# Will this change to a Trainium2 kernel pass its check?

The kernel runs 3 model parts in a row (unet, mamba780, pythia1b) on the 8 cores of one Trainium2 chip. It is written with Tile and Bass and kept as a source tree under src/, which a build step joins into one file. The check builds it, runs it in the instruction-level simulator with the race detector on, and compares the outputs with a reference. The source before the change passes.

## The change

~~~diff
--- a/src/common/order.py
+++ b/src/common/order.py
@@ -38,9 +38,12 @@
     def open(self, name):
         counts = self.sets[self.turn % SETS]
         self.turn += 1
-        done, s = {}, Section(counts)
+        done, s, nc = {}, Section(counts), self.tc.nc
         with self.tc.tile_critical(name=name, done=done):
             yield s
+            for c, engine in zip(counts, (nc.tensor, nc.scalar, nc.vector, nc.gpsimd)):
+                if c.n in c.early and c.tensors:
+                    c.up(engine.nop())
             for c in counts:
                 for n, tensors in sorted({**c.early, **({c.n: c.early.get(c.n, []) + c.tensors} if c.n else {})}.items()):
                     done[(c.sem, n)] = views(tensors)
--- a/src/mamba/prep.py
+++ b/src/mamba/prep.py
@@ -42,19 +42,20 @@
                         line.up(V.tensor_scalar(out=h[:, t, :], in0=src, scalar1=gain, scalar2=None, op0=ALU.mult))
                     else:
                         line.up(A.activation(out=h[:, t, :], in_=src, func=ACT.Copy, scale=gain))
-                    line.done(h)
+            if b >= 3:
+                line.done(h)
         s.pool.hold(V)
         for i in range(3):
             s.dve.hold(T, s.dve.up(V.tensor_scalar(out=dg[:, i, :], in0=a["eye"][:, :], scalar1=rs[:, i : i + 1], scalar2=None, op0=ALU.mult)))
             ins = T.matmul(a.bank[SCALE][:, 128 * i : 128 * i + 128], lhsT=a["ones32"][:, :], rhs=dg[:, i, :], start=True, stop=True)
         s.pe.hold(V, s.pe.up(ins))
         s.dve.up(V.tensor_copy(out=R[:, :], in_=a.bank[SCALE][:, 0:POS]))
+        s.dve.done(R, rs)
         s.pe.hold(V, kept)
         tail = a.half(RES)[:, 0:320].rearrange("p (c t) -> p c t", t=32)
         s.dve.up(V.tensor_copy(out=res[:, 0:10, :], in_=tail[:, :, 8:32]))
         s.dve.up(V.tensor_copy(out=res[:, 10:12, :], in_=tail[:, 0:2, 8:32]))
-        s.pool.owns(rs)
-        s.dve.owns(R, dg, rs, res, a["eye"], junk, ss)
+        s.dve.owns(dg, res, a["eye"], junk, ss)
         s.pe.owns(dg, a["ones32"])
         s.all_own(*y0, col, ident, *a.bank[0:7])
 def wrap(k):
--- a/src/mamba/rows.py
+++ b/src/mamba/rows.py
@@ -30,5 +30,6 @@
             s.dve.up(V.scalar_tensor_tensor(
                 out=y1s[:, i, :], in0=total[:, i, :], scalar=tot[:, 24 + i : 25 + i], in1=y0[:, bass.ds(pid * GROUP, GROUP)], op0=ALU.mult, op1=ALU.add))
             s.dve.owns(y0)
-        s.dve.owns(tot, total, y1s)
+        s.dve.done(y1s)
+        s.dve.owns(tot, total)
 
--- a/src/mamba/tail.py
+++ b/src/mamba/tail.py
@@ -25,8 +25,8 @@
         s.pe.hold(V, s.pe.up(ins))
         s.dve.up(V.tensor_copy(out=pay[:, 0:N], in_=bank[:, 0:N]))
         s.dve.up(V.tensor_copy(out=squares(pay[:, :]), in_=bank[:, N : N + SQ]))
+        s.dve.done(pay)
         s.pe.owns(y2, yg, wo, ones)
-        s.dve.owns(pay)
         s.all_own(bank)
 def finish(k, fill):
     nc, a = k.nc, k.arena
@@ -51,7 +51,8 @@
         s.dve.up(V.tensor_tensor(out=xp[:, 0:12, :], in0=mid[:, :, :], in1=res[:, :, :], op=ALU.add))
         s.dve.chain(V)
         s.dve.up(V.tensor_copy(out=xp[:, 12:16, :], in_=xp[:, 0:4, :]))
+        s.dve.done(xp)
         s.pe.owns(a["ident"])
-        s.dve.owns(xp, mid, res)
+        s.dve.owns(mid, res)
         s.all_own(pays, tot, bank)
 
--- a/src/pythia/attend.py
+++ b/src/pythia/attend.py
@@ -56,8 +56,9 @@
         s.dve.chain(V)
         s.pe.hold(V, mixed)
         up(V.tensor_tensor(out=mix[:, :, :], in0=t[:, :, :], in1=out[:, 0 : PART * B].rearrange("p (n b) -> p n b", b=B), op=ALU.add))
+        s.dve.done(mix)
         fill(s, 2)
         s.pe.owns(q, keys, v, a["one"], a["eye"], ident, ones)
-        s.dve.owns(q, key, a["py.vn"], t, mix, ident)
+        s.dve.owns(q, key, a["py.vn"], t, ident)
         s.all_own(kq, sT, nm, tot, e, p, pT, dg, score, line, turned, new, out)
 
--- a/src/pythia/finish.py
+++ b/src/pythia/finish.py
@@ -20,9 +20,10 @@
             e, line = (A, s.act) if h else (V, s.dve)
             s.pe.hold(e, done)
             line.up((A.copy if h else V.tensor_copy)(out=rows[:, 1024 * h : 1024 * h + 1024], in_=half[0:B, :]))
+            line.done(rows)
         s.pe.owns(ident, every)
-        s.act.owns(rows, a.bank[TURN[1]])
-        s.dve.owns(rows, a["py.xb"], a.bank[TURN[0]])
+        s.act.owns(a.bank[TURN[1]])
+        s.dve.owns(a["py.xb"], a.bank[TURN[0]])
         s.pe.owns(*(a.bank[b] for b in TURN))
         s.all_own(y, bank)
 
--- a/src/pythia/mlp.py
+++ b/src/pythia/mlp.py
@@ -21,9 +21,10 @@
         s.dve.up(V.tensor_tensor(out=pre[:, :, :], in0=bank[:, 0 : UP * B].rearrange("p (n b) -> p n b", b=B), in1=bias, op=ALU.add))
         s.dve.hold(A)
         s.act.up(A.activation(out=hid[:, :, :], in_=pre[:, :, :], func=ACT.Gelu_apprx_tanh))
+        s.act.done(hid)
         s.pe.owns(w, hm, bank)
         s.dve.owns(pre, bank, a["py.col"])
-        s.act.owns(pre, hid)
+        s.act.owns(pre)
 def outputs(k):
     nc, a = k.nc, k.arena
     T, V, mix, hid, wo, wd, part = nc.tensor, nc.vector, a["py.mix"], a["py.hid"], a["py.wo"], [a["py.wdown0"], a["py.wdown1"]], a["py.part"]
@@ -37,6 +38,7 @@
                 ins = T.matmul(out, lhsT=wo[:, t, cols], rhs=mix[:, t, :], start=False, stop=t == PART - 1)
         s.pe.hold(V, s.pe.up(ins))
         s.dve.up(V.tensor_copy(out=part[:, :, :].rearrange("p n b -> p (n b)"), in_=bank[:, 0 : IN * B]))
+        s.dve.done(part)
         s.pe.owns(mix, hid, wo, *wd, bank)
-        s.dve.owns(part, bank)
+        s.dve.owns(bank)
 
--- a/src/pythia/norm.py
+++ b/src/pythia/norm.py
@@ -37,14 +37,16 @@
         s.pool.up(P.tensor_tensor(out=cm[:, :, :], in0=c[:, :, :], in1=over("g_m"), op=ALU.mult))
         s.pool.chain(P)
         s.pool.up(P.tensor_tensor(out=hm[:, :, :], in0=cm[:, :, :], in1=over("b_m"), op=ALU.add))
+        s.pool.done(hm)
         s.dve.chain(V)
         up(V.tensor_tensor(out=xb[:, :, :], in0=c[:, :, :], in1=over("g_a"), op=ALU.mult))
         s.dve.chain(V)
         up(V.tensor_tensor(out=ha[:, :, :], in0=xb[:, :, :], in1=over("b_a"), op=ALU.add))
+        s.dve.done(ha)
         s.pe.owns(xp, x2, ones, bank)
         s.act.owns(var, bank)
-        s.pool.owns(col, c, cm, hm)
-        s.dve.owns(xp, x2, mean, var, c, xb, ha, col, bank)
+        s.pool.owns(col, c, cm)
+        s.dve.owns(xp, x2, mean, var, c, xb, col, bank)
 def residual(k):
     nc, a = k.nc, k.arena
     P, xb, col = nc.gpsimd, a["py.xb"], a["py.col"]
--- a/src/pythia/qkv.py
+++ b/src/pythia/qkv.py
@@ -24,16 +24,18 @@
         turned = s.pe.up(T.matmul(a.bank[ROPE[0]][:, 0:B], lhsT=rope[:, :], rhs=q[:, 0, :], start=True, stop=True))
         s.pe.hold(A, turned)
         s.act.up(A.copy(out=q[:, 0, :], in_=a.bank[ROPE[0]][:, 0:B]))
+        s.act.done(q)
         s.dve.hold(T)
         turned = s.pe.up(T.matmul(a.bank[ROPE[1]][:, 0:B], lhsT=rope[:, :], rhs=key[:, 0, :], start=True, stop=True))
         s.pe.hold(V, turned)
         s.dve.up(V.tensor_copy(out=key[:, 0, :], in_=a.bank[ROPE[1]][:, 0:B]))
+        s.dve.done(key)
         s.pe.hold(V, project(a["py.wv"], VAL))
         for n in range(PART):
             bias = at("b_v")[0] + n
             s.dve.up(V.tensor_scalar(out=vn[:, n, :], in0=a.bank[VAL][:, B * n : B * n + B], scalar1=col[:, bias : bias + 1], scalar2=None, op0=ALU.add))
         s.pe.owns(ha, a["py.wq"], a["py.wk"], a["py.wv"], rope)
-        s.act.owns(a["py.bq"], q, a.bank[Q], a.bank[ROPE[0]])
-        s.dve.owns(col, key, vn, a.bank[K], a.bank[VAL], a.bank[ROPE[1]])
-        s.pe.owns(q, key, *(a.bank[b] for b in (Q, K, VAL) + ROPE))
+        s.act.owns(a["py.bq"], a.bank[Q], a.bank[ROPE[0]])
+        s.dve.owns(col, vn, a.bank[K], a.bank[VAL], a.bank[ROPE[1]])
+        s.pe.owns(*(a.bank[b] for b in (Q, K, VAL) + ROPE))
 
~~~

## Review

The diff adds a nop increment in open of src/common/order.py and swaps several owns for done calls. In that file: what do done, owns, up, early, tensors and open do with counts, and how many sets of semaphores rotate?

~~~text
$ cat -n src/common/order.py | sed -n '1,80p'
1	from contextlib import contextmanager
2	SETS = 6
3	LINES = ("pe", "act", "dve", "pool", "aux")
4	def views(tensors):
5	    return [t[:] for t in {t.name: t for t in tensors}.values()]
6	class Count:
7	    def __init__(self, tc, name):
8	        self.sem, self.n, self.tensors, self.early = tc.alloc_semaphore(name), 0, [], {}
9	    def up(self, ins, by=1):
10	        ins.then_inc(self.sem, by)
11	        self.n += by
12	        return self.n
13	    def hold(self, engine, n=None):
14	        n = self.n if n is None else n
15	        if n > 0:
16	            engine.wait_ge(self.sem, n)
17	    def owns(self, *tensors):
18	        self.tensors += tensors
19	    def done(self, *tensors):
20	        self.early.setdefault(self.n, []).extend(tensors)
21	    def chain(self, engine):
22	        self.hold(engine)
23	class Section:
24	    def __init__(self, counts):
25	        for c in counts:
26	            c.n, c.tensors, c.early = 0, [], {}
27	        self.pe, self.act, self.dve, self.pool, self.aux = counts
28	        self.rows, self.values, self.sums = [], [], []
29	    def all_own(self, *tensors):
30	        for c in (self.pe, self.act, self.dve, self.pool, self.aux):
31	            if c.n:
32	                c.owns(*tensors)
33	class Sections:
34	    def __init__(self, tc):
35	        self.tc, self.turn = tc, 0
36	        self.sets = [[Count(tc, f"{line}{i}") for line in LINES] for i in range(SETS)]
37	    @contextmanager
38	    def open(self, name):
39	        counts = self.sets[self.turn % SETS]
40	        self.turn += 1
41	        done, s = {}, Section(counts)
42	        with self.tc.tile_critical(name=name, done=done):
43	            yield s
44	            for c in counts:
45	                for n, tensors in sorted({**c.early, **({c.n: c.early.get(c.n, []) + c.tensors} if c.n else {})}.items()):
46	                    done[(c.sem, n)] = views(tensors)
~~~

Lines 17-20 and 44-46 showed owns publishing tensors at the final count and done at the current count; line 36 makes six sets. From the src/mamba/prep.py hunk: which engines are behind line, what does moving done(h) under b >= 3 release, and are rs, R and h touched after their done?

~~~text
$ cat -n src/mamba/prep.py | sed -n '1,80p'
1	from concourse import mybir
2	from src.common.norm import rsqrt
3	from src.mamba.config import CH, EPS, POS
4	from src.mamba.plan import G_A
5	ALU = mybir.AluOpType
6	ACT = mybir.ActivationFunctionType
7	RES, SCALE = 5, 6
8	CUT = 768
9	def run(k):
10	    nc, a = k.nc, k.arena
11	    T, A, V = nc.tensor, nc.scalar, nc.vector
12	    y0, h, ss, rs, R, dg, junk, col, res, ident = [a[f"y0.{i}"] for i in range(3)], *(a["ma." + n] for n in ("h", "ss", "rs", "R", "dg", "junk", "col", "res")), a["ident"]
13	    with k.sections.open("ma.prep") as s:
14	        for i in range(3):
15	            s.act.chain(A)
16	            s.act.up(A.activation(out=junk[:, 0:CUT], in_=y0[i][:, 0:CUT], func=ACT.Square, accum_out=ss[:, i, 0:1]))
17	            s.act.chain(A)
18	            s.act.up(A.activation(out=junk[:, 0:256], in_=y0[i][:, 0:256], func=ACT.Square, accum_out=ss[:, i, 1:2]))
19	            x = y0[i][:, CUT:1280]
20	            s.dve.chain(V)
21	            s.dve.up(V.scalar_tensor_tensor(out=junk[:, CUT:1280], in0=x, scalar=1.0, in1=x, op0=ALU.mult, op1=ALU.mult, accum_out=ss[:, i, 2:3]))
22	            for c in range(10):
23	                at = 384 * (c % 2) + 128 * i
24	                ins = T.transpose(out=a.half(c // 2)[:, at : at + 128], in_=y0[i][:, 128 * c : 128 * c + 128], identity=ident[:, :])
25	        turned = s.pe.up(ins)
26	        for c in range(10):
27	            ins = T.transpose(out=a.half(RES)[:, 32 * c : 32 * c + 32], in_=y0[2][96:128, 128 * c : 128 * c + 128], identity=ident[96:128, 96:128])
28	        kept = s.pe.up(ins)
29	        s.act.hold(V)
30	        s.dve.chain(V)
31	        s.dve.up(V.tensor_reduce(out=rs[:, :], in_=ss[:, :, :], axis=mybir.AxisListType.X, op=ALU.add))
32	        s.dve.hold(nc.gpsimd)
33	        rsqrt(k, s, rs[:, :], rs[:, :], EPS, 1.0 / CH)
34	        for b in (0, 1, 2, 3, 4):
35	            e, line = (V, s.dve) if b % 2 else (A, s.act)
36	            s.pe.hold(e, turned)
37	            for c in (2 * b, 2 * b + 1):
38	                src = a.half(b)[:, 384 * (c % 2) : 384 * (c % 2) + POS]
39	                for t in (c, c + 10) if c < 2 else (c,):
40	                    gain = col[:, G_A + t : G_A + t + 1]
41	                    if b % 2:
42	                        line.up(V.tensor_scalar(out=h[:, t, :], in0=src, scalar1=gain, scalar2=None, op0=ALU.mult))
43	                    else:
44	                        line.up(A.activation(out=h[:, t, :], in_=src, func=ACT.Copy, scale=gain))
45	                    line.done(h)
46	        s.pool.hold(V)
47	        for i in range(3):
48	            s.dve.hold(T, s.dve.up(V.tensor_scalar(out=dg[:, i, :], in0=a["eye"][:, :], scalar1=rs[:, i : i + 1], scalar2=None, op0=ALU.mult)))
49	            ins = T.matmul(a.bank[SCALE][:, 128 * i : 128 * i + 128], lhsT=a["ones32"][:, :], rhs=dg[:, i, :], start=True, stop=True)
50	        s.pe.hold(V, s.pe.up(ins))
51	        s.dve.up(V.tensor_copy(out=R[:, :], in_=a.bank[SCALE][:, 0:POS]))
52	        s.pe.hold(V, kept)
53	        tail = a.half(RES)[:, 0:320].rearrange("p (c t) -> p c t", t=32)
54	        s.dve.up(V.tensor_copy(out=res[:, 0:10, :], in_=tail[:, :, 8:32]))
55	        s.dve.up(V.tensor_copy(out=res[:, 10:12, :], in_=tail[:, 0:2, 8:32]))
56	        s.pool.owns(rs)
57	        s.dve.owns(R, dg, rs, res, a["eye"], junk, ss)
58	        s.pe.owns(dg, a["ones32"])
59	        s.all_own(*y0, col, ident, *a.bank[0:7])
60	def wrap(k):
61	    with k.sections.open("ma.wrap") as s:
62	        for i in range(3):
63	            y0 = k.arena[f"y0.{i}"]
64	            s.pool.up(k.nc.gpsimd.tensor_copy(out=y0[:, 1280:1536], in_=y0[:, 0:256]))
65	            s.pool.owns(y0)
~~~

Prep lines 34-45 showed line alternating between dve for odd b and act for even b, so b 3 and 4 publish h once on each; after the diff's done, R gains no later access in the section. What does tile_critical do with the done dictionary named in order.py line 42, and in which library file?

~~~text
$ grep -rnE 'tile_critical|\bdone\b.*(dict|sem)|critical_done|done=' lib/concourse
(library or docs, not printed)
~~~

The search pointed to the tile_critical stub at lib/concourse/tile_rust.pyi lines 849-854, where done maps a semaphore and value to access patterns. Which accesses does a done entry cover, must each touched tensor appear at one value or at several, and when are the section semaphores cleared?

~~~text
$ cat -n lib/concourse/tile_rust.pyi | sed -n '845,922p'
(library or docs, not printed)
~~~

The stub printed a signature and no semantics, so coverage and clearing remain open. The docs directory is the other place for tile_critical: what do its pages say about done entries and repeated tensors?

~~~text
$ grep -rnE 'tile_critical|done=|`done`' docs
(library or docs, not printed)
~~~

The search pointed to docs/trainium-docs/programming-models/02-tile.md lines 118-160, the critical sections page; line 147 there says that a tile listed at more than one value needs every one of them, and that values count from entry. What further rules apply to final values?

~~~text
$ cat -n docs/trainium-docs/programming-models/02-tile.md | sed -n '116,178p'
(library or docs, not printed)
~~~

Lines 118-178 showed that Tile holds code after the section, where it depends on how the body used a listed tile, until that tile's value is reached, and item 1 demands true values; hazards now are a nop increment that reaches the last done count early, a tensor touched after its done, and a lost count. From engine.nop in the diff: does a nop's increment wait for the engine's earlier work?

~~~text
$ grep -rnE '\bnop\(|`nop`|[Nn]op.*(complet|drain|retire|increment|order|pipeline)|increments? .*(out of order|overtake|before an earlier)' docs
(library or docs, not printed)
~~~

The search in docs pointed to memories/02-psum.md lines 212-214, whose text says that a nop runs on the sequencer and, unless strict ordering is forced, waits just for dispatch of earlier instructions, so its increment may overtake them. Does lib's nop do anything that orders it, and how does the race detector treat sequencer increments?

~~~text
$ grep -rnE 'def nop\(|semaphore race|[Ss]em(aphore)?_?[Rr]ace|sequencer.*increment|increment.*sequencer' lib/concourse
(library or docs, not printed)
~~~

The search pointed to the nop declaration at bass_primitives_rust.pyi line 174 and to the detector stub race_detector.pyi with SemaphoreRace at line 42; the lines showed neither nop's order nor the rule. What does the detector stub say about increments and waits, and sequencer events?

~~~text
$ cat -n lib/concourse/race_detector.pyi | sed -n '1,80p'
(library or docs, not printed)
~~~

The nop declaration's order is still open, as is the difference between a data race and a semaphore race in the detector. From the engine.nop call in the diff and the detector names found: where do the docs say what the detector reports for increments that overtake?

~~~text
$ grep -rnE 'SemaphoreRace|semaphore race|race detector.*(semaphore|increment|wait)|(semaphore|increment).*race detector' docs
(library or docs, not printed)
~~~

The detector stub named SemaphoreRace as a class without its rule, and the docs search did not state it either. The nop declaration at bass_primitives_rust.pyi line 174 is the next place: does nop have an argument, default or comment that orders it after the engine's earlier instructions?

~~~text
$ cat -n lib/concourse/bass_primitives_rust.pyi | sed -n '150,205p'
(library or docs, not printed)
~~~

The stub lists nop with hint, cycle_cnt and nofuse, and shows no ordering argument, so the docs page decides. The earlier search cut lines 210-214 of memories/02-psum.md short: how may the nop increment pass earlier work, and what does the simulator report?

~~~text
$ cat -n docs/trainium-docs/memories/02-psum.md | sed -n '204,218p'
(library or docs, not printed)
~~~

Lines 208-214 of memories/02-psum.md answered it: nop runs on the sequencer and, unless strict ordering is forced, waits for dispatch of earlier instructions, not their completion, so its increment is no completion signal; those lines did not show what the detector reports for it. Question for the check: does the added nop increment on a shared semaphore reach the last done value ahead of the real producer?

## Verdict

1. The change moves tiles (R, rs, y1s, pay, xp, mix, rows, hid, part, hm, ha, q, key) from owns to done, keeps done(h) for b 3 and 4 alone and, in src/common/order.py, adds engine.nop() with an increment on each pe, act, dve or pool line where the last done count equals the final count and owned tensors remain.
2. Before, lines 9-12 and 44-46 of order.py gave each line increments attached to the instructions passed to up, and the final value published its tensors with the last of them.
3. Now a line that meets this condition gets n+1 increments in place of n. The nop follows directly on the same engine with no hold. In src/pythia/mlp.py, act.done(hid) follows the Gelu, the last act increment, and owns(pre) keeps tensors non-empty, so the nop fires. The norm hunk does the same for hm and ha.
4. Unless strict ordering is forced, the nop, which runs on the sequencer, waits for dispatch of earlier instructions, not for completion. With n-1 real increments landed, its increment can reach n, and Tile's wait for (sem, n) passes while the producer writes. Inside a section Tile does not order one body instruction after another. This risk weighs most and likely fires: two different increments can meet the wait.
5. Lost count: up also raises c.n, so the listed maximum is met; closed.
6. Early release in prep: lines 34-45 leave h unwritten after b 3 and 4, lines 47-51 put R and rs before done; closed there. Other files' later accesses were not opened, so that hazard stays open. The detector's exact label was not read; a semaphore race is likely.

Forecast: semaphore race.

## The check

~~~text
tile_stack_unet_mamba780_pythia1b.py: 43 modules, 1683 lines
E   concourse.bass_interp.WorkerRaceCondition: Worker process crashed during simulation: 1 (exit code 1), 2 (exit code 1), 3 (exit code 1), 4 (exit code 1), 5 (exit code 1), 6 (exit code 1), 7 (exit code 1), 8 (exit code 1)
E   Worker 1 raised bass_rust.SemaphoreRace: Activation (I-413) increments semaphore 117:act3 from 4 to 5 and is not ordered after Pool (I-4595)'s wait for it >= 1, which can be met by Activation (I-409) (incremented it to 1) and also by this update: on hardware the wait may pass after either.
E   (The other workers' errors are in this exception's `raised`, and on stderr.)
1 failed
~~~

## Finding the cause

The output answered that an Activation increment of act3 from 4 to 5, I-413, can meet Pool I-4595's wait for at least 1, a SemaphoreRace. check.log is to show whether I-413 is the added nop, with a source line, and which other semaphores the other workers named.

~~~text
$ grep -rnE 'SemaphoreRace|RaceCondition|I-413|I-409|I-4595|order\.py|norm\.py|prep\.py|qkv\.py' check.log
29:bass_rust.SemaphoreRace: Activation (I-413) increments semaphore 117:act3 from 4 to 5 and is not ordered after Pool (I-4595)'s wait for it >= 1, which can be met by Activation (I-409) (incremented it to 1) and also by this update: on hardware the wait may pass after either.
43:bass_rust.SemaphoreRace: Activation (I-413) increments semaphore 117:act3 from 4 to 5 and is not ordered after Pool (I-4595)'s wait for it >= 1, which can be met by Activation (I-409) (incremented it to 1) and also by this update: on hardware the wait may pass after either.
57:bass_rust.SemaphoreRace: Activation (I-413) increments semaphore 117:act3 from 4 to 5 and is not ordered after Pool (I-4595)'s wait for it >= 1, which can be met by Activation (I-409) (incremented it to 1) and also by this update: on hardware the wait may pass after either.
71:bass_rust.SemaphoreRace: Activation (I-413) increments semaphore 117:act3 from 4 to 5 and is not ordered after Pool (I-4595)'s wait for it >= 1, which can be met by Activation (I-409) (incremented it to 1) and also by this update: on hardware the wait may pass after either.
85:bass_rust.SemaphoreRace: Activation (I-413) increments semaphore 117:act3 from 4 to 5 and is not ordered after Pool (I-4595)'s wait for it >= 1, which can be met by Activation (I-409) (incremented it to 1) and also by this update: on hardware the wait may pass after either.
99:bass_rust.SemaphoreRace: Activation (I-413) increments semaphore 117:act3 from 4 to 5 and is not ordered after Pool (I-4595)'s wait for it >= 1, which can be met by Activation (I-409) (incremented it to 1) and also by this update: on hardware the wait may pass after either.
113:bass_rust.SemaphoreRace: Activation (I-413) increments semaphore 117:act3 from 4 to 5 and is not ordered after Pool (I-4595)'s wait for it >= 1, which can be met by Activation (I-409) (incremented it to 1) and also by this update: on hardware the wait may pass after either.
127:bass_rust.SemaphoreRace: Activation (I-413) increments semaphore 117:act3 from 4 to 5 and is not ordered after Pool (I-4595)'s wait for it >= 1, which can be met by Activation (I-409) (incremented it to 1) and also by this update: on hardware the wait may pass after either.
141:E   concourse.bass_interp.WorkerRaceCondition: Worker process crashed during simulation: 1 (exit code 1), 2 (exit code 1), 3 (exit code 1), 4 (exit code 1), 5 (exit code 1), 6 (exit code 1), 7 (exit code 1), 8 (exit code 1)
142:E   Worker 1 raised bass_rust.SemaphoreRace: Activation (I-413) increments semaphore 117:act3 from 4 to 5 and is not ordered after Pool (I-4595)'s wait for it >= 1, which can be met by Activation (I-409) (incremented it to 1) and also by this update: on hardware the wait may pass after either.
~~~

From the diff's done calls: which places in the whole of src/ use done or act.up?

~~~text
$ grep -rnE '\.done\(|\.act\.up\(|act\.owns|act\.hold|SETS|sections\.open' src
src/mamba/mix.py:9:    s.act.hold(T, soft[m])
src/mamba/mix.py:36:    s.act.hold(V, gated[m])
src/mamba/mix.py:39:    s.act.up(A.activation(out=yg[:, m, :], in_=y[:, m, :], func=mybir.ActivationFunctionType.Copy, scale=col[:, G_O + m : G_O + m + 1]))
src/mamba/tail.py:16:    with k.sections.open("ma.partial") as s:
src/mamba/tail.py:28:        s.dve.done(pay)
src/mamba/tail.py:35:    with k.sections.open("ma.finish") as s:
src/mamba/tail.py:44:        s.act.hold(V)
src/mamba/tail.py:54:        s.dve.done(xp)
src/mamba/decay.py:19:    s.act.hold(V, s.act.up(nc.scalar.activation(out=flat, in_=flat, func=ACT.Softplus)))
src/mamba/decay.py:59:        s.act.hold(T, spent[h - 2])
src/mamba/decay.py:71:        n = s.act.up(A.activation(out=a["ma.fade"][:, h, SEG[i] : SEG[i + 1]], in_=src, func=ACT.Exp, bias=a["ma.nrun"][:, i, h : h + 1], scale=1.0))
src/mamba/project.py:13:    with k.sections.open("ma.project") as s:
src/mamba/project.py:35:            soft[m] = s.act.up(A.activation(out=uc[:, m, :], in_=acc[:, m, :], func=ACT.Silu))
src/mamba/project.py:40:            gated[m] = s.act.up(A.activation(out=sg[:, m, :], in_=sg[:, m, :], func=ACT.Silu))
src/mamba/project.py:42:            s.act.hold(T, soft[GET])
src/mamba/project.py:44:            s.act.hold(T, spent[-1])
src/mamba/project.py:67:        s.pe.done(wu)
src/mamba/project.py:91:        s.act.owns(col)
src/mamba/setup.py:10:    with k.sections.open("ma.heads") as s:
src/mamba/setup.py:16:        s.act.up(nc.scalar.activation(out=na[:, :], in_=per[:, 0:6], func=ACT.Exp))
src/mamba/setup.py:21:        s.act.hold(nc.vector)
src/mamba/setup.py:25:        s.act.owns(per, na)
src/mamba/setup.py:27:    with k.sections.open("ma.blank") as s:
src/mamba/rows.py:15:            s.act.hold(T, freed[at - RING])
src/mamba/rows.py:19:        freed.append(s.act.up(A.copy(out=part[:, 2 * n : 2 * n + 2, i, :], in_=bank[:, 0:384].rearrange("p (s c) -> p s c", c=GROUP))))
src/mamba/rows.py:20:        s.act.owns(bank)
src/mamba/rows.py:22:    s.pe.done(yg, wo)
src/mamba/rows.py:23:    s.act.done(part)
src/mamba/rows.py:27:    with k.sections.open("ma.y1") as s:
src/mamba/rows.py:33:        s.dve.done(y1s)
src/mamba/prep.py:13:    with k.sections.open("ma.prep") as s:
src/mamba/prep.py:16:            s.act.up(A.activation(out=junk[:, 0:CUT], in_=y0[i][:, 0:CUT], func=ACT.Square, accum_out=ss[:, i, 0:1]))
src/mamba/prep.py:18:            s.act.up(A.activation(out=junk[:, 0:256], in_=y0[i][:, 0:256], func=ACT.Square, accum_out=ss[:, i, 1:2]))
src/mamba/prep.py:29:        s.act.hold(V)
src/mamba/prep.py:46:                line.done(h)
src/mamba/prep.py:53:        s.dve.done(R, rs)
src/mamba/prep.py:62:    with k.sections.open("ma.wrap") as s:
src/pythia/norm.py:15:    with k.sections.open("py.norm") as s:
src/pythia/norm.py:34:        s.act.hold(V, scaled)
src/pythia/norm.py:40:        s.pool.done(hm)
(104 lines in all)
~~~

check.log gave the same message for the eight workers and no source line for I-413; the grep list was cut at src/pythia/norm.py line 40. The diff places act.done(q) in src/pythia/qkv.py: how many act increments does that section make?

~~~text
$ cat -n src/pythia/qkv.py | sed -n '1,42p'
1	from concourse import mybir
2	from src.pythia.config import B, IN, PART, SCALE
3	from src.pythia.plan import at
4	ALU = mybir.AluOpType
5	ACT = mybir.ActivationFunctionType
6	Q, K, VAL, ROPE = 0, 1, 2, (3, 4)
7	def run(k):
8	    nc, a = k.nc, k.arena
9	    T, A, V, ha, q, key, vn, rope, col = nc.tensor, nc.scalar, nc.vector, a["py.ha"], a["py.q"], a["py.k"], a["py.vn"], a["rope"], a["py.col"]
10	    with k.sections.open("py.qkv") as s:
11	        def project(w, bank):
12	            for n in range(PART):
13	                for t in range(IN):
14	                    ins = T.matmul(a.bank[bank][:, B * n : B * n + B], lhsT=w[:, t, 128 * n : 128 * n + 128], rhs=ha[:, t, :], start=t == 0, stop=t == IN - 1)
15	            return s.pe.up(ins)
16	        s.pe.hold(A, project(a["py.wq"], Q))
17	        for n in range(PART):
18	            s.act.up(A.activation(out=q[:, n, :], in_=a.bank[Q][:, B * n : B * n + B], func=ACT.Identity, bias=a["py.bq"][:, n : n + 1], scale=SCALE))
19	        s.pe.hold(V, project(a["py.wk"], K))
20	        for n in range(PART):
21	            bias = at("b_k")[0] + n
22	            s.dve.up(V.tensor_scalar(out=key[:, n, :], in0=a.bank[K][:, B * n : B * n + B], scalar1=col[:, bias : bias + 1], scalar2=None, op0=ALU.add))
23	        s.act.hold(T)
24	        turned = s.pe.up(T.matmul(a.bank[ROPE[0]][:, 0:B], lhsT=rope[:, :], rhs=q[:, 0, :], start=True, stop=True))
25	        s.pe.hold(A, turned)
26	        s.act.up(A.copy(out=q[:, 0, :], in_=a.bank[ROPE[0]][:, 0:B]))
27	        s.act.done(q)
28	        s.dve.hold(T)
29	        turned = s.pe.up(T.matmul(a.bank[ROPE[1]][:, 0:B], lhsT=rope[:, :], rhs=key[:, 0, :], start=True, stop=True))
30	        s.pe.hold(V, turned)
31	        s.dve.up(V.tensor_copy(out=key[:, 0, :], in_=a.bank[ROPE[1]][:, 0:B]))
32	        s.dve.done(key)
33	        s.pe.hold(V, project(a["py.wv"], VAL))
34	        for n in range(PART):
35	            bias = at("b_v")[0] + n
36	            s.dve.up(V.tensor_scalar(out=vn[:, n, :], in0=a.bank[VAL][:, B * n : B * n + B], scalar1=col[:, bias : bias + 1], scalar2=None, op0=ALU.add))
37	        s.pe.owns(ha, a["py.wq"], a["py.wk"], a["py.wv"], rope)
38	        s.act.owns(a["py.bq"], a.bank[Q], a.bank[ROPE[0]])
39	        s.dve.owns(col, vn, a.bank[K], a.bank[VAL], a.bank[ROPE[1]])
40	        s.pe.owns(*(a.bank[b] for b in (Q, K, VAL) + ROPE))
~~~

From the cut grep: in src/pythia, which lines open sections, and where else do act counts and done calls occur?

~~~text
$ grep -rnE '\.done\(|act\.(up|hold|chain)|sections\.open|s\.act\b' src/pythia
src/pythia/norm.py:15:    with k.sections.open("py.norm") as s:
src/pythia/norm.py:32:        scaled = s.act.n
src/pythia/norm.py:34:        s.act.hold(V, scaled)
src/pythia/norm.py:40:        s.pool.done(hm)
src/pythia/norm.py:45:        s.dve.done(ha)
src/pythia/norm.py:47:        s.act.owns(var, bank)
src/pythia/norm.py:54:    with k.sections.open("py.residual") as s:
src/pythia/mlp.py:23:        s.act.up(A.activation(out=hid[:, :, :], in_=pre[:, :, :], func=ACT.Gelu_apprx_tanh))
src/pythia/mlp.py:24:        s.act.done(hid)
src/pythia/mlp.py:27:        s.act.owns(pre)
src/pythia/mlp.py:32:    with k.sections.open("py.outputs") as s:
src/pythia/mlp.py:41:        s.dve.done(part)
src/pythia/setup.py:8:    with k.sections.open("py.blank") as s:
src/pythia/setup.py:18:    with k.sections.open("py.rope") as s:
src/pythia/setup.py:32:    with k.sections.open(f"py.keys{first}") as s:
src/pythia/setup.py:35:            line, e = (s.act, A) if even else (s.dve, V)
src/pythia/setup.py:46:        s.act.owns(keys, a.bank[RING[0]])
src/pythia/finish.py:8:    with k.sections.open("py.finish") as s:
src/pythia/finish.py:20:            e, line = (A, s.act) if h else (V, s.dve)
src/pythia/finish.py:23:            line.done(rows)
src/pythia/finish.py:25:        s.act.owns(a.bank[TURN[1]])
src/pythia/attend.py:13:    with k.sections.open("py.attend") as s:
src/pythia/attend.py:33:        s.act.up(A.activation(out=e[:, :], in_=row, func=ACT.Exp, bias=nm[:, 0:1], scale=1.0, accum_out=tot[:, 0:1]))
src/pythia/attend.py:35:        s.act.hold(V)
src/pythia/attend.py:59:        s.dve.done(mix)
src/pythia/qkv.py:10:    with k.sections.open("py.qkv") as s:
src/pythia/qkv.py:18:            s.act.up(A.activation(out=q[:, n, :], in_=a.bank[Q][:, B * n : B * n + B], func=ACT.Identity, bias=a["py.bq"][:, n : n + 1], scale=SCALE))
src/pythia/qkv.py:23:        s.act.hold(T)
src/pythia/qkv.py:26:        s.act.up(A.copy(out=q[:, 0, :], in_=a.bank[ROPE[0]][:, 0:B]))
src/pythia/qkv.py:27:        s.act.done(q)
src/pythia/qkv.py:32:        s.dve.done(key)
src/pythia/qkv.py:38:        s.act.owns(a["py.bq"], a.bank[Q], a.bank[ROPE[0]])
~~~

Set 3 is chosen by the order in which sections are opened, as order.py line 39 printed. From those lines: where in src are the section functions called, and does any line's increment come from a DMA?

~~~text
$ grep -rnE '(prep|norm|qkv|attend|mlp|finish|setup|project|rows|tail|decay)\.[a-z_]+\(|\.up\((nc\.sync|.*dma)|s\.aux' src
src/mamba/layer.py:6:    prep.run(k)
src/mamba/layer.py:7:    setup.blank(k)
src/mamba/layer.py:9:    project.run(k)
src/mamba/layer.py:12:    tail.partial(k)
src/mamba/layer.py:15:    prep.wrap(k)
src/mamba/layer.py:16:    tail.finish(k, lambda s: rows.partial(k, s, 0, 12))
src/mamba/layer.py:23:    rows.finish(k, k.vpid)
src/mamba/project.py:55:        ready = decay.steps(k, s)
src/mamba/project.py:58:        ready = decay.sums(k, s, ready)
src/mamba/project.py:61:        decay.spread(k, s, 0, ready, spent)
src/mamba/project.py:62:        decay.spread(k, s, 1, ready, spent)
src/mamba/project.py:64:        decay.spread(k, s, 2, ready, spent)
src/mamba/project.py:65:        decay.spread(k, s, 3, ready, spent)
src/mamba/project.py:68:        decay.spread(k, s, 4, ready, spent)
src/mamba/project.py:69:        decay.spread(k, s, 5, ready, spent)
src/pythia/layer.py:4:    norm.run(k, fill)
src/pythia/layer.py:6:    qkv.run(k)
src/pythia/layer.py:8:    attend.run(k, lambda s, part: mlp.hidden(k, s, part))
src/pythia/layer.py:11:    mlp.outputs(k)
src/pythia/layer.py:13:    norm.residual(k)
src/pythia/layer.py:15:    finish.run(k)
src/schedule.py:30:    unet_setup.pads(k)
src/schedule.py:31:    pythia_setup.blank(k)
src/schedule.py:41:    unet_setup.spread(k, 7, 0, 3)
src/schedule.py:48:    unet_setup.columns(k)
src/schedule.py:49:    unet_setup.spread(k, 6, 3, 4)
src/schedule.py:50:    mamba_setup.vectors(k, 6)
src/schedule.py:53:    unet_setup.cut(k)
src/schedule.py:54:    pythia_setup.vectors(k, 6)
src/schedule.py:63:    pythia_setup.turn_keys(k, 0, 6)
src/unet/layer.py:10:    norm.first(k, k.arena["un.x"], 0)
src/unet/layer.py:22:    attend.run(k, both(k, 0))
src/unet/conv.py:19:            norm.turn(k, s, y, i)
src/unet/conv.py:36:        norm.apply(k, s, which, n, silu)
src/unet/attend.py:16:        ready = qkv.run(k, s, H)
src/unet/attend.py:25:                s.aux.hold(T)
src/unet/qkv.py:34:    s.aux.up(A.dma_start(out=q3[:, :], in_=kq3[64:128, bass.ds(k.apid % 2 * 256, 256)]), 16)
src/unet/qkv.py:44:    s.aux.owns(kq3, q3)
~~~

The qkv lines showed PART plus 1 act increments, PART unprinted, and the calls showed norm.first and attend.run in src/unet/layer.py; aux gets a DMA increment at src/unet/qkv.py line 34. Do src/unet files publish tensors through done on the act line, so that the new loop adds a nop there as well?

~~~text
$ grep -rnE '\.done\(|sections\.open|act\.up|act\.owns|pool\.hold|act\.hold\(P|hold\(nc\.gpsimd|hold\(P' src/unet
src/unet/norm.py:36:    dve.hold(P)
src/unet/norm.py:40:    s.pool.hold(V)
src/unet/norm.py:51:                s.act.up(nc.scalar.activation(out=out, in_=src, func=func, bias=B[:, j : j + 1], scale=A[:, j : j + 1]))
src/unet/norm.py:52:                s.act.done(hs)
src/unet/norm.py:56:                dve.done(hs)
src/unet/norm.py:62:    with k.sections.open("un.norm1") as s:
src/unet/setup.py:5:    with k.sections.open("un.pads") as s:
src/unet/setup.py:15:    with k.sections.open("un.columns") as s:
src/unet/setup.py:25:    with k.sections.open("un.spread") as s:
src/unet/setup.py:40:    with k.sections.open("un.cut") as s:
src/unet/conv.py:10:    with k.sections.open(name) as s:
src/unet/attend.py:14:    with k.sections.open("un.attend") as s:
src/unet/attend.py:35:            raised[u] = s.act.up(A.activation(out=p[:, u % 3, :], in_=bank[SCORE[u % 3]][:, :], func=ACT.Exp, bias=nmax[:, u : u + 1], scale=1.0, accum_out=total[:, u : u + 1]))
src/unet/attend.py:50:            copied[u] = s.act.up(A.copy(out=pT[:, u % 3, :], in_=half[:, 0:512]))
src/unet/attend.py:72:            s.dve.done(out)
src/unet/attend.py:89:        s.act.owns(qT, kq3)
src/unet/qkv.py:32:    s.act.up(A.activation(out=kq3[64:128, :], in_=KQ3[64:128, :], func=ACT.Identity, bias=col[64:128, 2:3], scale=EOF_SCALE))
src/unet/qkv.py:38:    n = s.act.up(A.activation(out=qT[:, :], in_=QT[:, :], func=ACT.Identity, bias=col[:, 1:2], scale=EOF_SCALE))
src/unet/qkv.py:39:    third = s.act.up(A.activation(out=kq3[0:64, :], in_=KQ3[0:64, :], func=ACT.Identity, bias=col[0:64, 2:3], scale=1.0))
src/unet/qkv.py:43:    s.act.owns(col)
src/unet/out.py:7:    with k.sections.open("un.out") as s:
src/unet/out.py:19:            s.dve.done(a[f"un.y0s{i}"])
~~~

The diff also adds done(pay) and done(xp) in src/mamba/tail.py, whose line 44 touches the act line: does each of the tail sections write or read those tiles after done?

~~~text
$ cat -n src/mamba/tail.py | sed -n '12,60p'
12	def partial(k):
13	    nc, a = k.nc, k.arena
14	    T, V, y2, yg, wo, ones, pay = nc.tensor, nc.vector, a["ma.y2"], a["ma.yg"], a["ma.wo"], a["ones"], a["ma.pay"]
15	    bank, last = a.bank[PART], slice(POS - TAIL, POS)
16	    with k.sections.open("ma.partial") as s:
17	        for m in range(VAL):
18	            T.matmul(bank[:, N : N + TAIL], lhsT=ones[:, :], rhs=y2[:, m, last], start=m == 0, stop=m == VAL - 1)
19	        for i in range(3):
20	            for m in range(VAL):
21	                T.matmul(bank[:, N + TAIL + i : N + TAIL + i + 1], lhsT=y2[:, m, 128 * i : 128 * i + 128], rhs=ones[:, 0:1], start=m == 0, stop=m == VAL - 1)
22	        for n in range(12):
23	            for m in range(VAL):
24	                ins = T.matmul(bank[:, TAIL * n : TAIL * n + TAIL], lhsT=wo[:, m, 128 * n : 128 * n + 128], rhs=yg[:, m, last], start=m == 0, stop=m == VAL - 1)
25	        s.pe.hold(V, s.pe.up(ins))
26	        s.dve.up(V.tensor_copy(out=pay[:, 0:N], in_=bank[:, 0:N]))
27	        s.dve.up(V.tensor_copy(out=squares(pay[:, :]), in_=bank[:, N : N + SQ]))
28	        s.dve.done(pay)
29	        s.pe.owns(y2, yg, wo, ones)
30	        s.all_own(bank)
31	def finish(k, fill):
32	    nc, a = k.nc, k.arena
33	    T, V, pays, tot, xp, res = nc.tensor, nc.vector, a["ma.pays"], a["ma.tot"], a["xp"], a["ma.res"]
34	    bank = a.bank[SUM]
35	    with k.sections.open("ma.finish") as s:
36	        fill(s)
37	        preload(k, LOGS)
38	        for r in range(8):
39	            ins = T.matmul(bank[:, 0:N], lhsT=a["ident"][:, :], rhs=pays[:, r, 0:N], start=r == 0, stop=r == 7)
40	        s.pe.up(ins)
41	        s.dve.up(V.tensor_reduce(out=tot[:, :], in_=squares(pays[:, :, :]).rearrange("p r c -> p c r"), axis=mybir.AxisListType.X, op=ALU.add))
42	        s.dve.hold(nc.scalar)
43	        rsqrt_act(k, s, tot[:, :], tot[:, :], 1.0 / INNER)
44	        s.act.hold(V)
45	        s.pe.hold(V)
46	        sums = bank[:, 0:N].rearrange("p (n t) -> p n t", t=TAIL)
47	        scale = tot[:, 0:TAIL].unsqueeze(1).to_broadcast([128, 12, TAIL])
48	        mid = a["ma.mid"]
49	        s.dve.up(V.tensor_tensor(out=mid[:, :, :], in0=sums, in1=scale, op=ALU.mult))
50	        s.dve.chain(V)
51	        s.dve.up(V.tensor_tensor(out=xp[:, 0:12, :], in0=mid[:, :, :], in1=res[:, :, :], op=ALU.add))
52	        s.dve.chain(V)
53	        s.dve.up(V.tensor_copy(out=xp[:, 12:16, :], in_=xp[:, 0:4, :]))
54	        s.dve.done(xp)
55	        s.pe.owns(a["ident"])
56	        s.dve.owns(mid, res)
57	        s.all_own(pays, tot, bank)
~~~

The diff adds done(mix) in src/pythia/attend.py before fill(s, 2), and layer.py line 8 passes mlp.hidden as fill: does anything read or write mix after its done?

~~~text
$ cat -n src/pythia/attend.py | sed -n '10,64p'
10	    q, key, keys, v = a["py.q"], a["py.k"], a["py.keys"], a["py.v"]
11	    kq, sT, nm, tot, e, p, pT, dg, t, mix = (a["py." + n] for n in ("kq", "sT", "nm", "tot", "e", "p", "pT", "dg", "t", "mix"))
12	    score, line, turned, new, out = (a.bank[b] for b in (SCORE, LINE, TURN, NEW, MIX))
13	    with k.sections.open("py.attend") as s:
14	        preload(k, LOGS)
15	        up = s.dve.up
16	        up(V.tensor_tensor(out=kq[:, :, :], in0=q[:, :, :], in1=key[:, :, :], op=ALU.mult))
17	        for b in range(B):
18	            for n in range(PART):
19	                ins = T.matmul(score[:, b : b + 1], lhsT=keys[:, n, b, :], rhs=q[:, n, b : b + 1], start=n == 0, stop=n == PART - 1)
20	        scored = s.pe.up(ins)
21	        s.dve.hold(T)
22	        for n in range(PART):
23	            ins = T.matmul(line[0:B, PAST : PAST + 1], lhsT=kq[:, n, :], rhs=a["one"][:, :], start=n == 0, stop=n == PART - 1)
24	        s.pe.up(ins)
25	        s.pe.hold(V, scored)
26	        copied = up(V.tensor_copy(out=sT[:, :], in_=score[:, 0:B]))
27	        fill(s, 0)
28	        s.dve.hold(T, copied)
29	        lined = s.pe.up(T.transpose(out=line[0:B, 0:PAST], in_=sT[:, :], identity=a["eye"][:, :]))
30	        s.pe.hold(V, lined)
31	        row = line[0:B, 0 : PAST + 1]
32	        s.dve.hold(A, up(V.tensor_reduce(out=nm[:, :], in_=row, axis=mybir.AxisListType.X, op=ALU.max, negate=True)))
33	        s.act.up(A.activation(out=e[:, :], in_=row, func=ACT.Exp, bias=nm[:, 0:1], scale=1.0, accum_out=tot[:, 0:1]))
34	        preload(k, GELU)
35	        s.act.hold(V)
36	        up(V.reciprocal(out=tot[:, :], in_=tot[:, :]))
37	        s.dve.chain(V)
38	        weighed = up(V.tensor_scalar(out=p[:, :], in0=e[:, :], scalar1=tot[:, 0:1], scalar2=None, op0=ALU.mult))
39	        s.dve.chain(V)
40	        diagonal = up(V.tensor_scalar(out=dg[:, :], in0=ident[0:B, 0:B], scalar1=e[:, PAST : PAST + 1], scalar2=tot[:, 0:1], op0=ALU.mult, op1=ALU.mult))
41	        fill(s, 1)
42	        s.dve.hold(T, weighed)
43	        half = a.half(TURN)[:, 0:B]
44	        back = s.pe.up(T.transpose(out=half, in_=p[:, 0:PAST], identity=ident[0:B, 0:B]))
45	        s.dve.hold(T, diagonal)
46	        own = s.pe.up(T.matmul(new[:, 0:B], lhsT=ones[0:B, 0:128], rhs=dg[:, :], start=True, stop=True))
47	        s.pe.hold(V, back)
48	        s.dve.hold(T, up(V.tensor_copy(out=pT[:, :], in_=half)))
49	        for b in range(B):
50	            for n in range(PART):
51	                ins = T.matmul(out[:, B * n + b : B * n + b + 1], lhsT=v[:, b, 128 * n : 128 * n + 128], rhs=pT[:, b : b + 1], start=True, stop=True)
52	        mixed = s.pe.up(ins)
53	        s.pe.hold(V, own)
54	        share = new[:, 0:B].unsqueeze(1).to_broadcast([128, PART, B])
55	        up(V.tensor_tensor(out=t[:, :, :], in0=a["py.vn"][:, :, :], in1=share, op=ALU.mult))
56	        s.dve.chain(V)
57	        s.pe.hold(V, mixed)
58	        up(V.tensor_tensor(out=mix[:, :, :], in0=t[:, :, :], in1=out[:, 0 : PART * B].rearrange("p (n b) -> p n b", b=B), op=ALU.add))
59	        s.dve.done(mix)
60	        fill(s, 2)
61	        s.pe.owns(q, keys, v, a["one"], a["eye"], ident, ones)
62	        s.dve.owns(q, key, a["py.vn"], t, ident)
63	        s.all_own(kq, sT, nm, tot, e, p, pT, dg, score, line, turned, new, out)
~~~

In attend.py, fill(s, 2) follows done(mix) and its body was not opened; tail.py lines 28-30 and 54-57 showed no access to pay or xp after done; src/unet/norm.py lines 51-52 showed act.done(hs) after act.up. Does a hold on the line's own count before the nop remove the overtaking?

The message names Activation I-413, which raises act3 from 4 to 5, and Pool I-4595's wait for at least 1, which I-409 or I-413 can meet. I-413 is likely the nop that the change adds to open in src/common/order.py through c.up(engine.nop()): src/unet/norm.py lines 51-52 raise act and call act.done(hs), so a final count can be an early one there. The nop runs on the sequencer, which, unless strict ordering is forced, waits for dispatch of the earlier activations and not for their completion. Its increment can therefore land while the count is still 0 and make it 1 before I-409 completes, so the wait passes early. Lines with increments on engine instructions alone did not allow that.

~~~diff
--- a/src/common/order.py
+++ b/src/common/order.py
@@ -43,6 +43,7 @@
             yield s
             for c, engine in zip(counts, (nc.tensor, nc.scalar, nc.vector, nc.gpsimd)):
                 if c.n in c.early and c.tensors:
+                    c.hold(engine)
                     c.up(engine.nop())
             for c in counts:
                 for n, tensors in sorted({**c.early, **({c.n: c.early.get(c.n, []) + c.tensors} if c.n else {})}.items()):
~~~

The nop's engine will wait for its line's full count first, so the nop's increment follows each real one, and the report on act3 should go away. The check likely passes; other accesses after an early done, such as in fill(s, 2), remain the open risk.

~~~text
tile_stack_unet_mamba780_pythia1b.py: 43 modules, 1684 lines
Relative error of output 0 in the simulator: 3.511e-03
Relative error of output 1 in the simulator: 5.358e-03
Relative error of output 2 in the simulator: 5.969e-03
1 passed
~~~

## Why

In src/common/order.py the change adds `c.up(engine.nop())` to a pe, act, dve or pool line that owns tensors and whose final count is also a `done` count. docs/trainium-docs/memories/02-psum.md says that, unless strict ordering is forced, the sequencer runs a nop once prior instructions are dispatched, complete or not. The failing run raised SemaphoreRace: Pool I-4595's wait for act3 >= 1 can be met by I-409 or by I-413, which takes act3 from 4 to 5. Adding only `c.hold(engine)` before the nop made the check pass, which bears this out. The message gives no source line: I-413 is likely this nop. In these runs the trailing nop's increment failed without a wait for its line's earlier count and held with one; the source before, without that nop, passed.

Read before the verdict: src/common/order.py:1-80, src/mamba/prep.py:1-80, lib/concourse/tile_rust.pyi:845-922, docs/trainium-docs/programming-models/02-tile.md:116-178, lib/concourse/race_detector.pyi:1-80, lib/concourse/bass_primitives_rust.pyi:150-205, docs/trainium-docs/memories/02-psum.md:204-218.
